# Will this change to a Trainium2 kernel pass its check?

The kernel runs 3 model parts in a row (w2v, aftf, olmo1) on the 8 cores of one Trainium2 chip. It is written with Tile and Bass and kept as a source tree under src/, which a build step joins into one file. The check builds it, runs it in the instruction-level simulator with the race detector on, and compares the outputs with a reference. The source before the change passes.

## The change

~~~diff
--- a/src/aftf/enter.py
+++ b/src/aftf/enter.py
@@ -6,7 +6,7 @@
     nc, a = K.nc, K.A
     sc = a["stg2"][0:64, 0, :]
     with section(K, "enter_aftf") as s:
-        ready = norms.mean_var(s, nc, sc, norms.stats(s, nc, x, sc))
+        ready = norms.mean_var(s, nc, sc)
         s.dve.wait(norms.rstd(s, nc, sc, EPS, a["power"][0:64, 0:1], ready))
         s.dve.tick(norms.normalize(nc, a["zg2"][:, :], x[:, :], sc))
         s.pool.tick(nc.gpsimd.tensor_tensor(out=a["xC"][:, :], in0=x[:, :], in1=a["bo2"][:, :], op=ALU.add))
--- a/src/aftf/groups.py
+++ b/src/aftf/groups.py
@@ -1,10 +1,10 @@
 from types import SimpleNamespace
 from src.aftf.config import BA, BM, BUP, EPS, GA, GM, MINE
-ENTER = SimpleNamespace(T=MINE, at=0, z="zg2", h="x1_s", vec="vec2", gain=GA, bias=BA, bank=0)
+ENTER = SimpleNamespace(T=MINE, at=0, z="zg2", h="x1_s", vec="vec2", gain=GA, bias=BA, bank=4)
 PROJECT = SimpleNamespace(T=MINE, mix="mix2_d", w="wo2", x="xC", z="zg2", scratch="stg2", row=1, eps=EPS, after="bd2", bank=0)
 def stripe(h):
     return SimpleNamespace(
-        T=32, at=32 * h, z="zg2", h=f"h2_s{h}", vec="vec2", gain=GM, bias=BM, bank=2 * h, hd=f"h2_d{h}", wup="wup2", hid=f"hid2_{h}", bup=BUP,
+        T=32, at=32 * h, z="zg2", h=f"h2_s{h}", vec="vec2", gain=GM, bias=BM, bank=4 - 4 * h, hd=f"h2_d{h}", wup="wup2", hid=f"hid2_{h}", bup=BUP,
         wdn="wdn2", ps=f"p2_{h}_s", pd=f"p2_{h}_d", x="xC", y="y2",
     )
 STRIPES = (stripe(0), stripe(1))
--- a/src/aftf/near.py
+++ b/src/aftf/near.py
@@ -3,26 +3,30 @@
 def columns(r):
     start = (0, 512, 896, 1152)[r]
     return slice(start, start + 512 - 128 * r)
-def run(K):
+def weigh(K):
     nc, a = K.nc, K.A
-    pos, nearT, m = a["pos"], a["nearT"], a["negmax"]
+    pos, m = a["pos"], a["negmax"]
     with section(K, "near") as s:
-        masked, emptied = [], []
         for t in range(4):
-            top = s.dve.tick(nc.vector.tensor_reduce(out=m[:, t : t + 1], in_=pos[:, t, :], axis=AX.X, op=ALU.max, negate=True))
-            s.act.wait(top)
+            s.act.wait(s.dve.tick(nc.vector.tensor_reduce(out=m[:, t : t + 1], in_=pos[:, t, :], axis=AX.X, op=ALU.max, negate=True)))
             ready = s.act.tick(nc.scalar.activation(out=pos[:, t, :], in_=pos[:, t, :], func=ACTF.Exp, bias=m[:, t : t + 1], scale=1.0))
             diag = pos[:, t, 128 * t : 128 * t + 128]
             s.pool.wait(ready)
-            masked.append(s.pool.tick(nc.gpsimd.affine_select(out=diag, in_=diag, pattern=[[-1, 128]], compare_op=ALU.is_ge, fill=0.0, base=0, channel_multiplier=1)))
+            s.pool.tick(nc.gpsimd.affine_select(out=diag, in_=diag, pattern=[[-1, 128]], compare_op=ALU.is_ge, fill=0.0, base=0, channel_multiplier=1))
+        s.last(s.act, m)
+        s.last(s.pool, pos)
+def flip(K):
+    nc, a = K.nc, K.A
+    pos, nearT = a["pos"], a["nearT"]
+    with section(K, "near_flip") as s:
+        emptied = []
         for r in range(4):
-            ps = a.half(4 + r % 2)
-            s.pe.wait(*masked, *emptied[r - 2 : r - 1])
+            ps = a.half(6 + r % 2)
+            s.pe.wait(*emptied[r - 2 : r - 1])
             for t in range(r, 4):
                 step = nc.tensor.transpose(ps[:, 128 * t : 128 * t + 128], pos[:, t, 128 * r : 128 * r + 128], a["ident"][:, :])
             s.dve.wait(s.pe.tick(step))
             emptied.append(s.dve.tick(nc.vector.tensor_copy(nearT[:, columns(r)], ps[:, 128 * r : 512])))
         s.last(s.pe, pos, a["ident"])
-        s.last(s.act, m)
-        s.last(s.dve, nearT, a.pair[2])
+        s.last(s.dve, nearT, a.pair[3])
 
--- a/src/common/consts.py
+++ b/src/common/consts.py
@@ -3,14 +3,16 @@
 PLAN = {
     "ident": (203 * KB, (128, 128), BF16, 0, 17),
     "power": (203 * KB + 256, (128, 8), F32, 0, 17),
+    "warm": (203 * KB + 288, (128, 8), F32, 0, 0),
     "ones": (204 * KB, (1, 512), BF16, 0, 17),
     "ident_f": (64 * KB + 512, (128, 128), F32, 0, 0),
 }
 def make(K):
+    K.nc.gpsimd.memset(K.A["power"][:, :], -0.5)
+    K.nc.scalar.copy(K.A["warm"][:, :], K.A["power"][:, :])
     nc, f, b = K.nc, K.A["ident_f"], K.A["ident"]
     nc.gpsimd.memset(f[:, :], 0.0)
     nc.gpsimd.affine_select(out=f[:, :], in_=f[:, :], pattern=[[-1, 128]], compare_op=ALU.not_equal, fill=1.0, base=0, channel_multiplier=1)
     nc.gpsimd.tensor_copy(b[:, :], f[:, :])
-    nc.gpsimd.memset(K.A["power"][:, :], -0.5)
     nc.gpsimd.memset(K.A["ones"][:, :], 1.0)
 
--- a/src/common/context.py
+++ b/src/common/context.py
@@ -13,9 +13,10 @@
     round: Any = None
     rank: Any = None
     def __post_init__(self):
-        self.rank = self.tc.nc.sync.partition_id()
         self.stream = Stream(self.tc)
         self.sems = [self.tc.alloc_semaphore("steps_" + e) for e in ENGINES]
+    def read_rank(self):
+        self.rank = self.nc.sync.partition_id()
     @property
     def nc(self):
         return self.tc.nc
--- a/src/common/finish.py
+++ b/src/common/finish.py
@@ -1,17 +1,21 @@
 from src.common.section import section
 from src.common.types import ALU
-def run(K, p):
+def run(K, p, stats=None):
     nc, a, T = K.nc, K.A, p.T
     x, y, rows = a[p.x], a[p.y], slice(p.at, p.at + T)
-    with section(K, "finish_" + p.y) as s:
+    with section(K, f"finish_{p.y}{p.at}") as s:
         for half in range(2):
-            ps, cols = a.bank(p.bank + half), slice(512 * half, 512 * half + 512)
+            ps, cols = a.bank(2 * half), slice(512 * half, 512 * half + 512)
             pd = a[f"{p.pd}{half}"]
             for j in range(4):
                 for r in range(8):
                     mm = nc.tensor.matmul(ps[rows, 128 * j : 128 * j + 128], lhsT=pd[:, r, T * j : T * j + T], rhs=a["ident"][:, :], start=r == 0, stop=r == 7)
             s.dve.wait(s.pe.tick(mm))
-            s.dve.tick(nc.vector.tensor_tensor(out=y[rows, cols], in0=x[rows, cols], in1=ps[rows, :], op=ALU.add))
+            done = s.dve.tick(nc.vector.tensor_tensor(out=y[rows, cols], in0=x[rows, cols], in1=ps[rows, :], op=ALU.add))
+            if stats:
+                s.dve.wait(done)
+                s.dve.tick(nc.vector.bn_stats(out=a[stats[0]][rows, stats[1], 2 + 6 * half : 8 + 6 * half], in_=y[rows, cols]))
+                s.last(s.dve, a[stats[0]])
             s.last(s.pe, pd, a["ident"])
-        s.last(s.dve, x, y, a.pair[p.bank // 2])
+        s.last(s.dve, x, y, a.pair[0], a.pair[1])
 
--- a/src/common/norms.py
+++ b/src/common/norms.py
@@ -2,13 +2,14 @@
 def stats(s, nc, x, sc):
     nc.vector.bn_stats(out=sc[:, 2:8], in_=x[:, 0:512])
     return s.dve.tick(nc.vector.bn_stats(out=sc[:, 8:14], in_=x[:, 512:1024]))
-def mean_var(s, nc, sc, ready):
-    s.dve.wait(ready)
+def mean_var(s, nc, sc, *ready):
+    s.dve.wait(*ready)
     return s.dve.tick(nc.vector.bn_aggr(out=sc[:, 0:2], in_=sc[:, 2:14].rearrange("p (a b) -> p a b", a=2)))
 def rstd(s, nc, sc, eps, power, ready):
+    v = sc[:, :, 1] if len(sc.shape) == 3 else sc[:, 1:2]
     s.pool.wait(ready)
-    s.pool.wait(s.pool.tick(nc.gpsimd.tensor_scalar(out=sc[:, 1:2], in0=sc[:, 1:2], scalar1=float(eps), scalar2=None, op0=ALU.add)))
-    return s.pool.tick(nc.gpsimd.tensor_tensor(out=sc[:, 1:2], in0=sc[:, 1:2], in1=power, op=ALU.pow))
+    s.pool.wait(s.pool.tick(nc.gpsimd.tensor_scalar(out=v, in0=v, scalar1=float(eps), scalar2=None, op0=ALU.add)))
+    return s.pool.tick(nc.gpsimd.tensor_tensor(out=v, in0=v, in1=power, op=ALU.pow))
 def shift(s, nc, sc, ready):
     s.pool.wait(ready)
     return s.pool.tick(nc.gpsimd.tensor_scalar(out=sc[:, 14:15], in0=sc[:, 0:1], scalar1=sc[:, 1:2], scalar2=-1.0, op0=ALU.mult, op1=ALU.mult))
--- a/src/common/project.py
+++ b/src/common/project.py
@@ -8,15 +8,15 @@
         for half in range(2):
             for r in range(8):
                 cols = slice(512 * half, 512 * half + 512)
-                mm = nc.tensor.matmul(a.bank(p.bank + half)[0:T, :], lhsT=mix[:, r, :], rhs=w[:, r, cols], start=r == 0, stop=r == 7)
-            s.pe.tick(mm)
-        s.last(s.pe, mix, w, a.pair[p.bank // 2])
+                mm = nc.tensor.matmul(a.bank(2 * half)[0:T, :], lhsT=mix[:, r, :], rhs=w[:, r, cols], start=r == 0, stop=r == 7)
+            s.free(s.pe.tick(mm), a.pair[half])
+        s.last(s.pe, mix, w)
 def norm(K, p):
     nc, a, T = K.nc, K.A, p.T
     x, z, sc = a[p.x], a[p.z], a[p.scratch][0:T, p.row, :]
     with section(K, "norm_" + p.x) as s:
         for half in range(2):
-            ps, cols = a.bank(p.bank + half), slice(512 * half, 512 * half + 512)
+            ps, cols = a.bank(2 * half), slice(512 * half, 512 * half + 512)
             s.dve.wait(s.dve.tick(nc.vector.tensor_tensor(out=x[:, cols], in0=x[:, cols], in1=ps[0:T, :], op=ALU.add)))
             ready = s.dve.tick(nc.vector.bn_stats(out=sc[:, 2 + 6 * half : 8 + 6 * half], in_=x[:, cols]))
         ready = norms.rstd(s, nc, sc, p.eps, a["power"][0:T, 0:1], norms.mean_var(s, nc, sc, ready))
@@ -24,14 +24,14 @@
         ready = s.dve.tick(norms.normalize(nc, z[0:T, :], x[:, :], sc))
         s.pool.wait(ready)
         s.pool.tick(nc.gpsimd.tensor_tensor(out=x[:, :], in0=x[:, :], in1=a[p.after][0:T, :], op=ALU.add))
-        s.last(s.dve, z, a.pair[p.bank // 2])
+        s.last(s.dve, z, a.pair[0], a.pair[1])
         s.last(s.pool, x, a[p.scratch], a["power"], a[p.after])
 def columns(K, p):
     nc, a, T = K.nc, K.A, p.T
     z, h, vec = a[p.z], a[p.h], a[p.vec]
     with section(K, "columns_" + p.h) as s:
         for half, clock in enumerate((s.dve, s.act)):
-            ps = a.half(p.bank + 2 + half)
+            ps = a.half(p.bank + half)
             for k in range(4):
                 x = z[p.at : p.at + T, :].rearrange("p (f k) -> p f k", k=8)[:, :, 4 * half + k]
                 step = nc.tensor.transpose(ps[:, T * k : T * k + T], x, a["ident"][p.at : p.at + T, p.at : p.at + T])
@@ -45,6 +45,6 @@
                 else:
                     step = nc.vector.tensor_scalar(out=out, in0=in_, scalar1=g, scalar2=b, op0=ALU.mult, op1=ALU.add)
             clock.tick(step)
-            s.last(clock, h, vec, a.pair[p.bank // 2 + 1])
+            s.last(clock, h, vec, a.pair[p.bank // 2])
         s.last(s.pe, z, a["ident"])
 
--- a/src/olmo1/enter.py
+++ b/src/olmo1/enter.py
@@ -6,27 +6,31 @@
     nc, a = K.nc, K.A
     sc, z, x = a["stg2"][0:32, 2, :], a["zg2"], y[0:32, :]
     with section(K, "enter_olmo1") as s:
-        ready = norms.mean_var(s, nc, sc, norms.stats(s, nc, x, sc))
+        ready = norms.mean_var(s, nc, sc)
         s.dve.wait(norms.rstd(s, nc, sc, EPS, a["power"][0:32, 0:1], ready))
         s.dve.tick(norms.normalize(nc, z[0:32, :], x, sc))
         s.last(s.dve, y, z, a["stg2"])
         s.last(s.pool, a["power"])
 def columns(K):
     nc, a = K.nc, K.A
-    z, z3, vec, ps = a["zg2"], a["z3_s"], a["vec3"], a.half(2)
+    z, z3, vec = a["zg2"], a["z3_s"], a["vec3"]
+    x = z[0:32, :].rearrange("p (f k) -> p f k", k=8)
     with section(K, "columns_olmo1") as s:
-        for k in range(8):
-            x = z[0:32, :].rearrange("p (f k) -> p f k", k=8)[:, :, k]
-            step = nc.tensor.transpose(ps[:, 32 * k : 32 * k + 32], x, a["ident"][0:32, 0:32])
-        s.dve.wait(s.pe.tick(step))
-        for c in range(16):
-            src = ps[:, 32 * (c % 8) : 32 * (c % 8) + 32]
-            step = nc.vector.tensor_scalar(out=z3[:, c, :], in0=src, scalar1=vec[:, c : c + 1], scalar2=None, op0=ALU.mult)
-        s.dve.tick(step)
+        for half, clock in enumerate((s.dve, s.act)):
+            ps = a.half(4 + half)
+            for k in range(4):
+                step = nc.tensor.transpose(ps[:, 32 * k : 32 * k + 32], x[:, :, 4 * half + k], a["ident"][0:32, 0:32])
+            clock.wait(s.pe.tick(step))
+            for k in range(8):
+                c, src = 8 * (k // 4) + 4 * half + k % 4, ps[:, 32 * (k % 4) : 32 * (k % 4) + 32]
+                if half:
+                    step = nc.scalar.mul(z3[:, c, :], src, vec[:, c : c + 1])
+                else:
+                    step = nc.vector.tensor_scalar(out=z3[:, c, :], in0=src, scalar1=vec[:, c : c + 1], scalar2=None, op0=ALU.mult)
+            s.free(clock.tick(step), z3, a.pair[2], vec)
         for h in range(2):
             step = nc.vector.tensor_copy(a["y2c"][:, 4 * h : 4 * h + 4, :].rearrange("p s n -> p (s n)"), a["y2"][0:32, :])
         s.dve.tick(step)
         s.last(s.pe, z, a["ident"])
-        s.last(s.dve, vec, a["y2"], a["y2c"])
-        s.free((s.dve, 1), z3, a.pair[1])
+        s.last(s.dve, a["y2"], a["y2c"])
 
--- a/src/schedule.py
+++ b/src/schedule.py
@@ -24,17 +24,20 @@
     a, load_ = K.A, K.stream.issue
     A, B, (C, D), P = GROUP["A"], GROUP["B"], aftf_groups.STRIPES, aftf_groups.PROJECT
     load_(K, "first", load.first(K))
-    load.vectors(K)
-    load_(K, "heads", load.heads(K) + aftf_load.positions(K) + load.kept(K))
+    K.read_rank()
+    load.norm_vectors(K)
     consts.make(K)
+    load_(K, "heads", load.entered(K) + load.heads(K) + aftf_load.positions(K) + load.kept(K))
+    load.other_vectors(K)
     with exchange.round_of(K, 6, "h0_1", "mixA_d", "mixB_d", "hA_d", "pA_d0", "pA_d1"):
         load.cast(K, 0, 16)
         w2v_enter.run(K)
         gather(K, "h0_1", "h0_s")
         load.biases(K)
         load.cast(K, 16, 39)
+        near.weigh(K)
         qkv.run(K, 0)
-        near.run(K)
+        near.flip(K)
         load.residual(K)
         qkv.run(K, 1, load.second(K) + aftf_load.early(K))
         aftf_load.vectors(K)
@@ -48,17 +51,17 @@
         project.norm(K, A)
         project.columns(K, A)
         gather(K, "hA_d", "hA_s")
-        attend.steps(K, both, 6)
+        attend.steps(K, both, 4)
         mlp.run(K, A, range(4), loads=olmo1_load.gate_up(K, 0) + olmo1_load.gate_up(K, 1))
         mlp.run(K, A, downs=range(4), beside=both)
+        scatter(K, "pA_d0", "pA_s0")
+        mlp.run(K, A, downs=range(4, 8), beside=both)
+        scatter(K, "pA_d1", "pA_s1")
         scatter(K, "mixB_d", "mixB_s")
-        scatter(K, "pA_d0", "pA_s0")
-        mlp.run(K, A, downs=range(4, 8))
-        scatter(K, "pA_d1", "pA_s1")
         aftf_load.cast(K)
         olmo1_load.cast(K)
     with exchange.round_of(K, 6, "x1_d", "hB_d", "mix2_d", "h2_d0", "h2_d1", "y0_root"):
-        finish.run(K, A)
+        finish.run(K, A, ("stg2", 0))
         enter.run(K, a["yA"])
         project.matmuls(K, B)
         project.columns(K, aftf_groups.ENTER)
@@ -84,7 +87,7 @@
         mlp.run(K, C, downs=range(4, 8))
         scatter(K, "p2_0_d1", "p2_0_s1")
         mlp.run(K, D, range(4))
-        finish.run(K, C)
+        finish.run(K, C, ("stg2", 2))
         olmo1_enter.run(K, a["y2"])
         mlp.run(K, B, downs=(4, 5))
         olmo1_enter.columns(K)
@@ -95,6 +98,7 @@
         for name in ("pB_{}0", "pB_{}1", "p2_1_{}0", "p2_1_{}1"):
             scatter(K, name.format("d"), name.format("s"))
         gateup.quarter(K, 0, olmo1_load.gate_up(K, 2) + olmo1_load.gate_up(K, 3))
+        gateup.quarter(K, 1)
         finish.run(K, B)
         finish.run(K, D)
     with exchange.round_of(K, 9, "y0_root", "y1_root", "res3", "hid3_d0", "hid3_d1", "hid3_d2", "hid3_d3", "y2_root0", "y2_root1"):
@@ -102,12 +106,11 @@
         down.selector(K)
         load_(K, "olmo1_4", olmo1_load.down(K, 2) + olmo1_load.down(K, 3))
         for q in range(4):
-            if q:
+            if q > 1:
                 gateup.quarter(K, q)
             gather(K, f"hid3_d{q}", f"hid3_s{q}")
-            if q == 1:
-                stores.send_stripes(K, a["y0_root"], w2v.B.stripes, a["yB"])
-                stores.send_stripes(K, a["y1_root"], ((0, 1), (256, 1)), a["y2"])
+        stores.send_stripes(K, a["y0_root"], w2v.B.stripes, a["yB"])
+        stores.send_stripes(K, a["y1_root"], ((0, 1), (256, 1)), a["y2"])
         stores.store(K, 0, a["y0_root"])
         stores.store(K, 1, a["y1_root"])
         for i in range(2):
--- a/src/w2v/enter.py
+++ b/src/w2v/enter.py
@@ -5,27 +5,50 @@
 from src.w2v.load import BA, GA
 TILES, ROWS = 5, 80
 def run(K):
-    nc, a = K.nc, K.A
+    nc, a, st = K.nc, K.A, K.A["st1"]
     with section(K, "enter_w2v") as s:
-        seen = [stats(K, s, t) for t in range(2)]
-        rows = norms.stats(s, nc, a["xe1"], a["st1"][0:ROWS, TILES, :])
-        z = [normalize(K, s, t, seen[t]) for t in range(2)]
-        seen.append(stats(K, s, 2))
-        row_columns(K, s, rows, lambda: seen.append(stats(K, s, 3)))
-        seen.append(stats(K, s, 4))
-        z += [normalize(K, s, t, seen[t]) for t in range(2, TILES)]
-        flip(K, s, z)
+        first = std(K, s, 0, 3, [stats(K, s, t) for t in range(3)][-1])
+        more = [stats(K, s, t) for t in (3, 4)][-1]
+        for t in (0, 1, 2):
+            flip(K, s, t, normalize(K, s, t, first))
+        second = std(K, s, 3, 5, more)
+        rows = norms.stats(s, nc, a["xe1"], st[0:ROWS, TILES, :])
+        for t in (3, 4):
+            flip(K, s, t, normalize(K, s, t, second))
+        sc = st[0:ROWS, TILES, :]
+        ready = norms.rstd(s, nc, sc, EPS, a["power"][0:ROWS, 0:1], norms.mean_var(s, nc, sc, rows))
+        full = s.pe.n
+        for k in range(8):
+            empty(K, s, (s.act, s.dve)[k % 2], a["h0_0"][:, k, :], a.half(k)[:, 0:BLOCK], k, (s.pe, full))
+        s.dve.wait(ready)
+        s.pe.wait(s.dve.tick(norms.normalize(nc, a["xe1"][:, :], a["xe1"][:, :], sc)))
+        row_columns(K, s)
         s.last(s.pe, a["ident"], a["xe1"], *(a[f"xt{t}"] for t in range(TILES)))
-        s.last(s.pool, a["st1"], a["power"])
+        s.last(s.pool, st, a["power"])
         for e in (s.act, s.dve):
-            s.last(e, a["h0_0"], a["h0_s"], a["vec1"], a["st1"], a.pair[0], a.pair[1])
+            s.last(e, a["h0_0"], a["h0_s"], a["vec1"], st, *a.pair)
 def stats(K, s, t):
     return norms.stats(s, K.nc, K.A[f"xt{t}"], K.A["st1"][:, t, :])
+def std(K, s, t0, t1, ready):
+    nc, st = K.nc, K.A["st1"]
+    for t in range(t0, t1):
+        ready = norms.mean_var(s, nc, st[:, t, :], ready)
+    ready = norms.rstd(s, nc, st[:, t0:t1, :], EPS, K.A["power"][:, 0 : t1 - t0], ready)
+    odd = t0 + 1 - t0 % 2
+    return norms.shift(s, nc, st[:, odd, :], ready)
 def normalize(K, s, t, ready):
     nc, x, sc = K.nc, K.A[f"xt{t}"][:, :], K.A["st1"][:, t, :]
-    ready = norms.rstd(s, nc, sc, EPS, K.A["power"][:, 0:1], norms.mean_var(s, nc, sc, ready))
-    s.act.wait(norms.shift(s, nc, sc, ready))
+    if t % 2 == 0:
+        s.dve.wait(ready)
+        return s.dve.tick(norms.normalize(nc, x, x, sc))
+    s.act.wait(ready)
     return s.act.tick(nc.scalar.activation(out=x, in_=x, func=ACTF.Identity, bias=sc[:, 14:15], scale=sc[:, 1:2]))
+def flip(K, s, t, ready):
+    nc, x = K.nc, K.A[f"xt{t}"][:, :].rearrange("p (f k) -> p f k", k=8)
+    s.pe.wait(ready)
+    for k in range(8):
+        step = nc.tensor.transpose(K.A.half(k)[:, 128 * t : 128 * t + 128], x[:, :, k], K.A["ident"][:, :])
+    return s.pe.tick(step)
 def empty(K, s, clock, out, in_, k, full):
     nc, vec = K.nc, K.A["vec1"]
     g, b = vec[:, GA + k : GA + k + 1], vec[:, BA + k : BA + k + 1]
@@ -33,29 +56,15 @@
     if clock is s.act:
         return s.act.tick(nc.scalar.activation(out=out, in_=in_, func=ACTF.Identity, bias=b, scale=g))
     return s.dve.tick(nc.vector.tensor_scalar(out=out, in0=in_, scalar1=g, scalar2=b, op0=ALU.mult, op1=ALU.add))
-def row_columns(K, s, ready, between):
-    nc, a, sc = K.nc, K.A, K.A["st1"][0:ROWS, TILES, :]
-    x = a["xe1"]
-    ready = norms.rstd(s, nc, sc, EPS, a["power"][0:ROWS, 0:1], norms.mean_var(s, nc, sc, ready))
-    s.dve.wait(ready)
-    s.pe.wait(s.dve.tick(norms.normalize(nc, x[:, :], x[:, :], sc)))
-    between()
+def row_columns(K, s):
+    nc, a = K.nc, K.A
+    x = a["xe1"][:, :].rearrange("p (f k) -> p f k", k=8)
+    s.pe.wait((s.act, s.act.n), (s.dve, s.dve.n - 1))
     for half, clock in enumerate((s.act, s.dve)):
-        ps = a.half(2 + half)
+        ps = a.half(6 + half)
         for k in range(4):
-            c = x[:, :].rearrange("p (f k) -> p f k", k=8)[:, :, 4 * half + k]
-            step = nc.tensor.transpose(ps[:, ROWS * k : ROWS * k + ROWS], c, a["ident"][0:ROWS, 0:ROWS])
+            step = nc.tensor.transpose(ps[:, ROWS * k : ROWS * k + ROWS], x[:, :, 4 * half + k], a["ident"][0:ROWS, 0:ROWS])
         full = s.pe.tick(step)
         for k in range(4):
             empty(K, s, clock, a["h0_s"][:, 4 * half + k, :], ps[:, ROWS * k : ROWS * k + ROWS], 4 * half + k, full)
-def flip(K, s, z):
-    nc, a, emptied = K.nc, K.A, []
-    s.pe.wait(*z)
-    for k in range(8):
-        ps = a.half(k % 2)[:, 0:BLOCK]
-        s.pe.wait(*emptied[k - 2 : k - 1])
-        for t in range(TILES):
-            x = a[f"xt{t}"][:, :].rearrange("p (f k) -> p f k", k=8)[:, :, k]
-            step = nc.tensor.transpose(ps[:, 128 * t : 128 * t + 128], x, a["ident"][:, :])
-        emptied.append(empty(K, s, (s.act, s.dve)[k % 2], a["h0_0"][:, k, :], ps, k, s.pe.tick(step)))
 
--- a/src/w2v/groups.py
+++ b/src/w2v/groups.py
@@ -7,5 +7,5 @@
         T=g.mine, mix=f"mix{n}_d", w="wo1", x="x" + n, z="zg", h=f"h{n}_s", scratch="stg1", row="AB".index(n), vec="vec1", gain=GM, bias=BM, eps=EPS,
         after="bd1", bank=bank, hd=f"h{n}_d", wup="wup1", hid="hid" + n, bup=BUP, wdn="wdn1", ps=f"p{n}_s", pd=f"p{n}_d", y="y" + n, at=0,
     )
-GROUP = {"A": names(A, 0), "B": names(B, 0)}
+GROUP = {"A": names(A, 4), "B": names(B, 4)}
 
--- a/src/w2v/load.py
+++ b/src/w2v/load.py
@@ -4,10 +4,11 @@
 from src.w2v.config import A, B, rows
 GA, BA, BQ, BK, BV, GM, BM, BUP = 0, 8, 16, 17, 18, 19, 27, 35
 def first(K):
-    x, xe, xt = K.ins["w2v_x"], K.A["xe1"], [K.A[f"xt{t}"] for t in range(5)]
-    tiles = [(xt[t], xt[t][:, :], x[128 * t : 128 * t + 128, :]) for t in range(5)]
-    rest = [(xe, xe[0:64, :], x[bass.ds(K.rank * 64 + 640, 64), :]), (xe, xe[64:80, :], x[bass.ds(K.rank * 16 + 1152, 16), :])]
-    return tiles[:2] + rest + tiles[2:]
+    x, xt = K.ins["w2v_x"], [K.A[f"xt{t}"] for t in range(5)]
+    return [(xt[t], xt[t][:, :], x[128 * t : 128 * t + 128, :]) for t in range(5)]
+def entered(K):
+    x, xe = K.ins["w2v_x"], K.A["xe1"]
+    return [(xe, xe[0:64, :], x[bass.ds(K.rank * 64 + 640, 64), :]), (xe, xe[64:80, :], x[bass.ds(K.rank * 16 + 1152, 16), :])]
 def kept(K):
     out = []
     for g in (A, B):
@@ -19,11 +20,15 @@
     return [folded(K, f"w{n}1", "w2v_w_" + n) for n in "vkq"]
 def second(K):
     return [blocked(K, "wo1", "w2v_w_o"), folded(K, "wup1", "w2v_w_up"), blocked(K, "wdn1", "w2v_w_down")]
-def vectors(K):
+def norm_vectors(K):
+    vectors(K, (("g_a", GA, 8), ("b_a", BA, 8)))
+def other_vectors(K):
     nc, i, s = K.nc, K.ins, K.A["vec1_b"]
-    for name, c, n in (("g_a", GA, 8), ("b_a", BA, 8), ("b_v", BV, 1), ("b_k", BK, 1), ("b_q", BQ, 1), ("g_m", GM, 8), ("b_m", BM, 8)):
-        nc.scalar.dma_start(out=s[:, c : c + n], in_=i["w2v_" + name][:].rearrange("(p k) -> p k", k=n))
+    vectors(K, (("b_v", BV, 1), ("b_k", BK, 1), ("b_q", BQ, 1), ("g_m", GM, 8), ("b_m", BM, 8)))
     nc.scalar.dma_start(out=s[:, BUP : BUP + 4], in_=i["w2v_b_up"][:].rearrange("(j p) -> p j", p=128), allow_slow_non_contiguous=True)
+def vectors(K, names):
+    for name, c, n in names:
+        K.nc.scalar.dma_start(out=K.A["vec1_b"][:, c : c + n], in_=K.ins["w2v_" + name][:].rearrange("(p k) -> p k", k=n))
 def cast(K, c0, c1):
     K.nc.gpsimd.tensor_copy(K.A["vec1"][:, c0:c1], K.A["vec1_b"][:, c0:c1])
 def biases(K):
~~~

## Review

The diff reorders src/schedule.py: near.run becomes near.weigh before qkv.run(K, 0) and near.flip after it, attend.steps drops from 6 to 4, and scatters of pA_d0, pA_d1 and mixB_d change order. What stands between these steps in the unchanged schedule?

~~~text
$ cat -n src/schedule.py | sed -n '18,97p'
18	    nc = tc.nc
19	    with nc.sbuf_tensor("arena", [128, arena.SIZE // 4], arena.F32) as slab:
20	        K = Kernel(tc, ins, outs, arena.Arena(nc, slab, PLAN))
21	        with tc.manual_schedule():
22	            stages(K)
23	def stages(K):
24	    a, load_ = K.A, K.stream.issue
25	    A, B, (C, D), P = GROUP["A"], GROUP["B"], aftf_groups.STRIPES, aftf_groups.PROJECT
26	    load_(K, "first", load.first(K))
27	    load.vectors(K)
28	    load_(K, "heads", load.heads(K) + aftf_load.positions(K) + load.kept(K))
29	    consts.make(K)
30	    with exchange.round_of(K, 6, "h0_1", "mixA_d", "mixB_d", "hA_d", "pA_d0", "pA_d1"):
31	        load.cast(K, 0, 16)
32	        w2v_enter.run(K)
33	        gather(K, "h0_1", "h0_s")
34	        load.biases(K)
35	        load.cast(K, 16, 39)
36	        qkv.run(K, 0)
37	        near.run(K)
38	        load.residual(K)
39	        qkv.run(K, 1, load.second(K) + aftf_load.early(K))
40	        aftf_load.vectors(K)
41	        olmo1_load.vectors(K)
42	        aftf_load.biases(K)
43	        both = attend.Attend(K, (w2v.A, w2v.B))
44	        attend.steps(K, both, 12)
45	        scatter(K, "mixA_d", "mixA_s")
46	        attend.steps(K, both, 4)
47	        project.matmuls(K, A)
48	        project.norm(K, A)
49	        project.columns(K, A)
50	        gather(K, "hA_d", "hA_s")
51	        attend.steps(K, both, 6)
52	        mlp.run(K, A, range(4), loads=olmo1_load.gate_up(K, 0) + olmo1_load.gate_up(K, 1))
53	        mlp.run(K, A, downs=range(4), beside=both)
54	        scatter(K, "mixB_d", "mixB_s")
55	        scatter(K, "pA_d0", "pA_s0")
56	        mlp.run(K, A, downs=range(4, 8))
57	        scatter(K, "pA_d1", "pA_s1")
58	        aftf_load.cast(K)
59	        olmo1_load.cast(K)
60	    with exchange.round_of(K, 6, "x1_d", "hB_d", "mix2_d", "h2_d0", "h2_d1", "y0_root"):
61	        finish.run(K, A)
62	        enter.run(K, a["yA"])
63	        project.matmuls(K, B)
64	        project.columns(K, aftf_groups.ENTER)
65	        x1 = gather(K, "x1_d", "x1_s", later=True)
66	        project.norm(K, B)
67	        project.columns(K, B)
68	        x1()
69	        gather(K, "hB_d", "hB_s")
70	        mix.run(K, aftf_load.late(K))
71	        scatter(K, "mix2_d", "mix2_s")
72	        stores.send_stripes(K, a["y0_root"], w2v.A.stripes, a["yA"])
73	        mlp.run(K, B, range(3))
74	        project.matmuls(K, P)
75	        project.norm(K, P)
76	        mlp.run(K, B, (3,))
77	        for p in (C, D):
78	            project.columns(K, p)
79	            gather(K, p.hd, p.h)
80	        mlp.run(K, B, downs=(0, 1, 2, 3))
81	    with exchange.round_of(K, 7, "p2_0_d0", "p2_0_d1", "p2_1_d0", "p2_1_d1", "pB_d0", "pB_d1", "z3_d"):
82	        mlp.run(K, C, range(4), range(4), loads=olmo1_load.down(K, 0) + olmo1_load.down(K, 1))
83	        scatter(K, "p2_0_d0", "p2_0_s0")
84	        mlp.run(K, C, downs=range(4, 8))
85	        scatter(K, "p2_0_d1", "p2_0_s1")
86	        mlp.run(K, D, range(4))
87	        finish.run(K, C)
88	        olmo1_enter.run(K, a["y2"])
89	        mlp.run(K, B, downs=(4, 5))
90	        olmo1_enter.columns(K)
91	        z3 = gather(K, "z3_d", "z3_s", later=True)
92	        mlp.run(K, B, downs=(6, 7))
93	        mlp.run(K, D, downs=range(8))
94	        z3()
95	        for name in ("pB_{}0", "pB_{}1", "p2_1_{}0", "p2_1_{}1"):
96	            scatter(K, name.format("d"), name.format("s"))
97	        gateup.quarter(K, 0, olmo1_load.gate_up(K, 2) + olmo1_load.gate_up(K, 3))
~~~

The printed stages run attend.steps with 12, 4 and 6 around project.matmuls(K, A), and mlp.run takes beside=both once; the change makes 6 into 4 and adds a second beside=both. From schedule.py lines 43-53: how many steps does attend hold, which banks does it take, and what pulls the rest?

~~~text
$ cat -n src/w2v/attend.py | sed -n '1,80p'
1	from src.common.section import section
2	from src.common.types import ACTF, ALU, AX
3	from src.w2v.config import BLOCK
4	def units(g, b):
5	    q0, n = g.spans[b]
6	    return [(g, b, e, q0 + 128 * i, 128 * i) for i in range(n // 128) for e in range(2)] + [(g, b, None, q0 + n - 64, n - 64)]
7	def pieces(g, b):
8	    q, end = g.spans[b][0], sum(g.spans[b])
9	    while q < end:
10	        stop = min(end, (q // 256 + 1) * 256)
11	        yield q - g.spans[b][0], q // 256, q % 256 // 32, (stop - q) // 32
12	        q = stop
13	class Attend:
14	    def __init__(self, K, groups):
15	        self.K, self.s, self.i = K, None, 0
16	        self.todo = [u for g in groups for b in range(2) for u in units(g, b)]
17	        self.exps, self.scaled, self.flipped, self.copied, self.mixed = [], [], [], [], []
18	    def into(self, s, flips):
19	        assert len(self.flipped) == len(self.copied) or self.flipped[-1][1] in flips, "transposes wait in a bank that is given up"
20	        self.s, self.flips = s, flips
21	    def ends(self, i):
22	        return 0 <= i < len(self.todo) and (i + 1 == len(self.todo) or self.todo[i + 1][:2] != self.todo[i][:2])
23	    def step(self):
24	        K, s, i, n = self.K, self.s, self.i, len(self.todo)
25	        if 0 <= i - 4 < n:
26	            self.copied.append(copy(K, s, self.todo[i - 4], i - 4, *self.flipped[i - 4]))
27	        if i < n:
28	            self.exps.append(weigh(K, s, self.todo[i], i, self.exps[-2:-1], [m for m, _ in self.flipped[i - 4 : i - 3]]))
29	        if 0 <= i - 3 < n:
30	            n_free = len(self.flips) - 1
31	            bank = self.flips[(i - 3) % len(self.flips)]
32	            self.flipped.append(flip(K, s, i - 3, bank, self.scaled[i - 3], self.copied[-1 - n_free : -n_free or None]))
33	        if 0 <= i - 1 < n:
34	            self.scaled.append(scale(K, s, i - 1, self.exps[i - 1]))
35	        if self.ends(i - 4):
36	            self.mixed.append(mix(K, s, *self.todo[i - 4][:2], self.copied[-2:], self.mixed[-1:]))
37	        self.i += 1
38	def weigh(K, s, unit, i, pair_free, p_free):
39	    nc, a = K.nc, K.A
40	    g, b, e, q0, _ = unit
41	    q, kT, pair, p, att = a["q" + g.name], a["kT"], a.pair[i % 2], a[f"p{i % 4}"], a["att1"]
42	    st = att[:, i, :]
43	    s.pe.wait(*pair_free)
44	    for half in range(2):
45	        c = BLOCK * b + 320 * half
46	        for e1 in (0, 1) if e is None else (e,):
47	            rows = slice(64 * e1, 64 * e1 + 64)
48	            out, cols = (pair[rows, half, 0:320], slice(q0, q0 + 64)) if e is None else (pair[:, half, 0:320], slice(q0, q0 + 128))
49	            step = nc.tensor.matmul(out, lhsT=q[rows, cols], rhs=kT[rows, c : c + 320], start=True, stop=True)
50	    s.dve.wait(s.pe.tick(step))
51	    top = s.dve.tick(nc.vector.tensor_reduce(out=st[:, 0:1], in_=pair[:, :, 0:320], axis=AX.XY, op=ALU.max, negate=True))
52	    s.act.wait(top, *p_free)
53	    out = p[:, :].rearrange("p (h c) -> p h c", h=2)
54	    s.last(s.pe, q, kT)
55	    s.last(s.act, pair, att, p)
56	    return s.act.tick(nc.scalar.activation(out=out, in_=pair[:, :, 0:320], func=ACTF.Exp, bias=st[:, 0:1], scale=1.0, accum_out=st[:, 1:2]))
57	def scale(K, s, i, ready):
58	    nc, p, att = K.nc, K.A[f"p{i % 4}"], K.A["att1"]
59	    st = att[:, i, :]
60	    s.dve.wait(ready)
61	    s.dve.wait(s.dve.tick(nc.vector.reciprocal(st[:, 2:3], st[:, 1:2])))
62	    s.last(s.dve, p, att)
63	    return s.dve.tick(nc.vector.tensor_scalar(out=p[:, :], in0=p[:, :], scalar1=st[:, 2:3], scalar2=None, op0=ALU.mult))
64	def flip(K, s, i, bank, ready, bank_free):
65	    nc, p, ps = K.nc, K.A[f"p{i % 4}"], K.A.half(bank)
66	    s.pe.wait(ready, *bank_free)
67	    for r in range(5):
68	        step = nc.tensor.transpose(ps[:, 128 * r : 128 * r + 128], p[:, 128 * r : 128 * r + 128], K.A["ident"][:, :])
69	    s.last(s.pe, p, K.A["ident"], K.A.pair[bank // 2])
70	    return s.pe.tick(step), bank
71	def copy(K, s, unit, i, ready, bank):
72	    nc, a = K.nc, K.A
73	    _, b, e, _, c = unit
74	    cols = a.half(bank)[:, 0:640].rearrange("p (r t) -> p r t", r=5)
75	    clock, put = (s.dve, nc.vector.tensor_copy) if i % 4 == 3 else (s.act, nc.scalar.copy)
76	    clock.wait(ready)
77	    for e1 in (0, 1) if e is None else (e,):
78	        pT, n = a[f"pT{2 * b + e1}"], 64 if e is None else 128
79	        step = put(pT[:, :, c : c + n], cols[:, :, 64 * e1 : 64 * e1 + 64] if e is None else cols)
80	        s.last(clock, pT, a.pair[bank // 2])
~~~

Those lines show weigh's matmuls into a.pair[i % 2] waiting for the exp two steps back, and flip on the half of a bank from self.flips; the step total and the puller lie beyond. From attend.py line 80, continuing: what do mix and steps do with banks 4 to 7, and how are sections re-entered between groups?

~~~text
$ cat -n src/w2v/attend.py | sed -n '80,130p'
80	        s.last(clock, pT, a.pair[bank // 2])
81	    return clock.tick(step)
82	def mix(K, s, g, b, ready, bank_free):
83	    nc, a, n = K.nc, K.A, g.spans[b][1]
84	    out, mixed = a.bank(5)[:, 0:n], a[f"mix{g.name}_s"]
85	    s.pe.wait(*ready, *bank_free)
86	    for r in range(5):
87	        for e in range(2):
88	            rows, pT = slice(64 * e, 64 * e + 64), a[f"pT{2 * b + e}"]
89	            step = nc.tensor.matmul(out[rows, :], lhsT=a["v"][:, 5 * b + r, rows], rhs=pT[:, r, 0:n], start=r == 0, stop=r == 4)
90	            s.last(s.pe, pT, a["v"])
91	    s.dve.wait(s.pe.tick(step))
92	    for c, h, s0, ns in pieces(g, b):
93	        step = nc.vector.tensor_copy(mixed[:, s0 : s0 + ns, 32 * h : 32 * h + 32], out[:, c : c + 32 * ns].rearrange("p (s i) -> p s i", i=32))
94	    s.last(s.dve, mixed, a.pair[2])
95	    return s.dve.tick(step)
96	def steps(K, attend, n):
97	    with section(K, f"attend{attend.i}") as s:
98	        attend.into(s, (4, 6))
99	        for _ in range(n):
100	            attend.step()
~~~

The diff uses s.free, s.last, clock.tick, s.pe.n and a.pair. Which lines of src/common/section.py define section, the clocks, free and last?

~~~text
$ grep -rnE . src/common/section.py
1:from contextlib import contextmanager
2:ENGINES = ("tensor", "scalar", "vector", "gpsimd")
3:def whole(t):
4:    return t[tuple(slice(None) for _ in t.shape)]
5:class Clock:
6:    def __init__(self, section, engine, sem):
7:        self.section, self.engine, self.sem, self.n, self.seen = section, engine, sem, 0, {}
8:    def tick(self, step):
9:        step.then_inc(self.sem, 1)
10:        self.n += 1
11:        return self, self.n
12:    def wait(self, *marks):
13:        for clock, n in marks:
14:            if clock.section is self.section and self.seen.get(clock, 0) < n:
15:                self.seen[clock] = n
16:                self.engine.wait_ge(clock.sem, n)
17:class Section:
18:    def __init__(self, nc, sems, done):
19:        self.done, self.at_end, self.loads = done, {}, {}
20:        self.sp = Clock(self, nc.sync, None)
21:        self.clocks = [Clock(self, getattr(nc, e), sem) for e, sem in zip(ENGINES, sems)]
22:        self.pe, self.act, self.dve, self.pool = self.clocks
23:    def free(self, mark, *tensors):
24:        self.done.setdefault((mark[0].sem, mark[1]), []).extend(map(whole, tensors))
25:    def last(self, clock, *tensors):
26:        for t in tensors:
27:            self.at_end[clock, t.name] = t
28:    def close(self):
29:        for (clock, _), t in self.at_end.items():
30:            self.free((clock, clock.n), t)
31:        for c in self.clocks:
32:            if c.n:
33:                self.done.setdefault((c.sem, c.n), [])
34:@contextmanager
35:def section(K, name):
36:    done = {}
37:    with K.nc.named_scope(name), K.tc.tile_critical(name=name, done=done):
38:        s = Section(K.nc, K.sems, done)
39:        yield s
40:        s.close()
~~~

section.py lines 12-16 show a wait on a mark of another section is dropped, and lines 23-30 hand tensors over by done. attend.py line 98 gives flips (4, 6), while the diff moves w2v GROUP columns to bank 4. Which lines set Arena's half, bank and pair, and the groups' spans and mine?

~~~text
$ grep -rnE 'def (half|bank|pair)|self\.pair|psum|spans|mine|BLOCK =|attend\.|\.into\(|beside|bank=|\.half\(' src
src/olmo1/enter.py:16:    z, z3, vec, ps = a["zg2"], a["z3_s"], a["vec3"], a.half(2)
src/schedule.py:43:        both = attend.Attend(K, (w2v.A, w2v.B))
src/schedule.py:44:        attend.steps(K, both, 12)
src/schedule.py:46:        attend.steps(K, both, 4)
src/schedule.py:51:        attend.steps(K, both, 6)
src/schedule.py:53:        mlp.run(K, A, downs=range(4), beside=both)
src/common/arena.py:22:        self.pair = [nc.alloc_psum_tensor(f"pair{i}", [128, 2, 512], F32) for i in range(PAIRS)]
src/common/arena.py:25:    def bank(self, i):
src/common/arena.py:26:        return self.pair[i // 2][:, i % 2, :]
src/common/arena.py:27:    def half(self, i):
src/common/arena.py:28:        return self.pair[i // 2][:, i % 2, :].bitcast(BF16)
src/common/mlp.py:47:def run(K, p, ups=(), downs=(), beside=None, loads=()):
src/common/mlp.py:51:        if beside:
src/common/mlp.py:52:            beside.into(s, (4,))
src/common/mlp.py:53:        for other, steps in ((None, up(K, s, p, banks, ups)), (beside, down(K, s, p, banks, downs))):
src/common/project.py:34:            ps = a.half(p.bank + 2 + half)
src/aftf/mix.py:41:        he = flip(K, s, a.half(3)[:, 0:512], heT, heN, heavy)
src/aftf/mix.py:45:        hv = flip(K, s, a.half(0)[:, 0:512], hvT, hvN, both)
src/aftf/groups.py:3:ENTER = SimpleNamespace(T=MINE, at=0, z="zg2", h="x1_s", vec="vec2", gain=GA, bias=BA, bank=0)
src/aftf/groups.py:4:PROJECT = SimpleNamespace(T=MINE, mix="mix2_d", w="wo2", x="xC", z="zg2", scratch="stg2", row=1, eps=EPS, after="bd2", bank=0)
src/aftf/groups.py:7:        T=32, at=32 * h, z="zg2", h=f"h2_s{h}", vec="vec2", gain=GM, bias=BM, bank=2 * h, hd=f"h2_d{h}", wup="wup2", hid=f"hid2_{h}", bup=BUP,
src/aftf/near.py:19:            ps = a.half(4 + r % 2)
src/build.py:121:            mine = bound(body) | {x.arg for x in args}
src/build.py:122:            mine -= {g for x in ast.walk(n) if isinstance(x, ast.Global) for g in x.names}
src/build.py:123:            inner = [s for s in scopes if not isinstance(s, frozenset)] + [mine]
src/build.py:133:            mine = {x.id for g in n.generators for x in ast.walk(g.target) if isinstance(x, ast.Name)}
src/build.py:134:            inner = [s for s in scopes if not isinstance(s, frozenset)] + [mine]
src/w2v/config.py:10:    spans: tuple
src/w2v/config.py:15:    def mine(self):
src/w2v/groups.py:7:        T=g.mine, mix=f"mix{n}_d", w="wo1", x="x" + n, z="zg", h=f"h{n}_s", scratch="stg1", row="AB".index(n), vec="vec1", gain=GM, bias=BM, eps=EPS,
src/w2v/groups.py:8:        after="bd1", bank=bank, hd=f"h{n}_d", wup="wup1", hid="hid" + n, bup=BUP, wdn="wdn1", ps=f"p{n}_s", pd=f"p{n}_d", y="y" + n, at=0,
src/w2v/enter.py:44:        ps = a.half(2 + half)
src/w2v/enter.py:55:        ps = a.half(k % 2)[:, 0:BLOCK]
src/w2v/attend.py:5:    q0, n = g.spans[b]
src/w2v/attend.py:8:    q, end = g.spans[b][0], sum(g.spans[b])
src/w2v/attend.py:11:        yield q - g.spans[b][0], q // 256, q % 256 // 32, (stop - q) // 32
src/w2v/attend.py:65:    nc, p, ps = K.nc, K.A[f"p{i % 4}"], K.A.half(bank)
src/w2v/attend.py:74:    cols = a.half(bank)[:, 0:640].rearrange("p (r t) -> p r t", r=5)
src/w2v/attend.py:83:    nc, a, n = K.nc, K.A, g.spans[b][1]
src/w2v/attend.py:97:    with section(K, f"attend{attend.i}") as s:
(44 lines in all)
~~~

arena.py lines 22-28 place half(4) and bank(4) in the same bytes of pair[2], and attend.py names (4, 6) while mlp.py line 52 names (4,). From attend.py line 16: how many units do the spans give, so that the unit whose transposes wait after 16 steps is known?

~~~text
$ cat -n src/w2v/config.py | sed -n '1,40p'
1	from dataclasses import dataclass
2	from concourse import bass
3	D, HEADS, HD, HID = 1024, 16, 64, 4096
4	BLOCK, BLOCKS, TOKENS = 640, 2, 1280
5	EPS = 1e-5
6	@dataclass(frozen=True)
7	class Group:
8	    name: str
9	    stripes: tuple
10	    spans: tuple
11	    @property
12	    def tokens(self):
13	        return 256 * len(self.stripes)
14	    @property
15	    def mine(self):
16	        return 32 * len(self.stripes)
17	A = Group("A", ((1, 2), (513, 2)), ((0, 320), (320, 192)))
18	B = Group("B", ((0, 2), (512, 2), (1024, 1)), ((0, 320), (320, 448)))
19	def rows(ap, first, step, start, n):
20	    if step == 1:
21	        return ap[bass.ds(start + first, n), :]
22	    return ap.rearrange("(n two) d -> n two d", two=2)[bass.ds(start + first // 2, n), first % 2, :]
~~~

config.py lines 17-18 and attend.py line 6 give A 5 plus 3 units and B 5 plus 7, so 20 units and 24 steps; after 16 steps unit 12 has been flipped into bank 4 and not copied. mlp.run with beside=both takes the remaining steps after 12, 4 and 4. How many steps does each beside run pull, and on which banks?

~~~text
$ cat -n src/common/mlp.py | sed -n '1,75p'
1	from src.common.section import section
2	from src.common.types import ACTF
3	def chunks(T):
4	    n = 8 if 8 * T <= 512 else 4
5	    return [(r, n) for r in range(0, 8, n)]
6	class Banks:
7	    def __init__(self, K, s):
8	        self.K, self.s, self.i, self.emptied = K, s, 0, []
9	    def take(self, n):
10	        self.s.pe.wait(*self.emptied[-2:-1] if self.i > 1 else ())
11	        self.i += 1
12	        return self.K.A.bank(6 + (self.i - 1) % 2)[:, 0:n]
13	    def give(self, mark):
14	        self.emptied.append(mark)
15	        return mark
16	def up(K, s, p, banks, tiles):
17	    nc, a, T = K.nc, K.A, p.T
18	    h, w, hid = a[p.hd], a[p.wup], a[p.hid]
19	    for j in tiles:
20	        for r0, nr in chunks(T):
21	            ps = banks.take(nr * T)
22	            for k in range(8):
23	                cols = h[:, r0 : r0 + nr, T * k : T * k + T]
24	                mm = nc.tensor.matmul(ps, lhsT=w[:, k, 128 * j : 128 * j + 128], rhs=cols, start=k == 0, stop=k == 7)
25	            s.act.wait(s.pe.tick(mm))
26	            b, out = a[p.vec][:, p.bup + j : p.bup + j + 1], hid[:, j, r0 * T : r0 * T + nr * T]
27	            s.last(s.pe, h, w)
28	            s.last(s.act, hid, a[p.vec], a.pair[3])
29	            banks.give(s.act.tick(nc.scalar.activation(out=out, in_=ps, func=ACTF.Gelu_apprx_tanh, bias=b)))
30	            yield
31	def down(K, s, p, banks, tiles):
32	    nc, a, T = K.nc, K.A, p.T
33	    w, hid = a[p.wdn], a[p.hid]
34	    s.pe.wait(*banks.emptied[-1:])
35	    for j in tiles:
36	        for r0, nr in chunks(T):
37	            ps = banks.take(nr * T)
38	            for k in range(4):
39	                mm = nc.tensor.matmul(ps, lhsT=w[:, k, 128 * j : 128 * j + 128], rhs=hid[:, k, r0 * T : r0 * T + nr * T], start=k == 0, stop=k == 3)
40	            e, copy = ((s.dve, nc.vector.tensor_copy), (s.act, nc.scalar.copy))[banks.i % 2]
41	            e.wait(s.pe.tick(mm))
42	            out = a[f"{p.ps}{j // 4}"]
43	            s.last(s.pe, w, hid)
44	            s.last(e, out, a.pair[3])
45	            banks.give(e.tick(copy(out[:, r0 : r0 + nr, T * (j % 4) : T * (j % 4) + T], ps.rearrange("p (s t) -> p s t", t=T))))
46	            yield
47	def run(K, p, ups=(), downs=(), beside=None, loads=()):
48	    a = K.A
49	    with section(K, f"mlp_{p.hid}_{len(ups)}{len(downs)}") as s:
50	        banks = Banks(K, s)
51	        if beside:
52	            beside.into(s, (4,))
53	        for other, steps in ((None, up(K, s, p, banks, ups)), (beside, down(K, s, p, banks, downs))):
54	            for _ in steps:
55	                if banks.i == 1:
56	                    K.stream.put(K, s, loads, (s.pe, 1))
57	                if other:
58	                    other.step()
~~~

mlp.py lines 35-36 and 53-58 pull one step per down tile for T 64, four per beside run: 12+4+4+4 = 24 steps, so mixB is complete after the first beside run and the second finds no attend work left. The banks of mlp's own matmuls are 6 and 7. Next, from the diff's PLAN hunk and moved sections: where do warm's bytes, pos, negmax, stg2, hid3 and the exchange tiles lie, and for which stages?

~~~text
$ grep -rnE '\(20[2-7] \* KB|"(pos|negmax|nearT|stg2|st1|xe1|vec1_b|pA_s0|pA_s1|mixB_s|mixB_d|y2c|kT|q[AB]|hid3[_a-z0-9]*)": |f"hid3.*KB|nc\.scalar\.mul' src
src/olmo1/plan.py:14:    **{f"hid3_s{q}": ((62 + q) * KB, (128, 2, 256), BF16, 16, 17) for q in range(4)},
src/olmo1/plan.py:15:    **{f"hid3_d{q}": ((102 + 8 * q) * KB, (128, 8, 512), BF16, 16, 17) for q in range(4)},
src/olmo1/plan.py:19:    "y2c": (16 * KB, (32, 8, 256), BF16, 15, 17),
src/common/consts.py:4:    "ident": (203 * KB, (128, 128), BF16, 0, 17),
src/common/consts.py:5:    "power": (203 * KB + 256, (128, 8), F32, 0, 17),
src/common/consts.py:6:    "ones": (204 * KB, (1, 512), BF16, 0, 17),
src/aftf/plan.py:4:    "pos": (42 * KB, (128, 4, 512), BF16, 0, 9),
src/aftf/plan.py:5:    "nearT": (156 * KB + 256, (128, 1280), BF16, 0, 10),
src/aftf/plan.py:23:    "zg2": (205 * KB, (64, 1024), BF16, 8, 15),
src/aftf/plan.py:34:    "stg2": (197 * KB + 512, (128, 3, 16), F32, 4, 15),
src/aftf/plan.py:35:    "negmax": (198 * KB + 512, (128, 8), F32, 0, 10),
src/w2v/plan.py:5:    "xe1": (56 * KB, (80, 1024), BF16, 0, 0),
src/w2v/plan.py:13:    "qA": (135 * KB, (128, 512), BF16, 1, 6),
src/w2v/plan.py:14:    "qB": (136 * KB, (128, 768), BF16, 1, 6),
src/w2v/plan.py:15:    "kT": (137 * KB + 512, (128, 1280), BF16, 1, 6),
src/w2v/plan.py:31:    "mixB_s": (116 * KB, (128, 8, 96), BF16, 3, 7),
src/w2v/plan.py:32:    "mixB_d": (117 * KB + 512, (128, 8, 96), BF16, 0, 7),
src/w2v/plan.py:45:    "vec1_b": (199 * KB, (128, 40), BF16, 0, 1),
src/w2v/plan.py:49:    "st1": (62 * KB + 512, (128, 6, 16), F32, 0, 1),
~~~

olmo1/plan.py line 14 puts hid3_s1 at 63 KB for stages 16 to 17, and consts.py gives warm 203 KB plus 288, where power's 128x8 F32 ends and before ones at 204 KB. As gateup.quarter(K, 1) now precedes finish(B) and finish(D): which tiles lie between 30 and 69 KB, and until which stage?

~~~text
$ grep -rnE '\(\(?[3-6][0-9] (\*|\+)|f"p|"y[0-9AB]|"p[AB2]' src
src/olmo1/down.py:10:    sel, res, y, out = a["sel"], a["res3"], a[f"y3_{i}"], a.bank(4 + 2 * i)[:, 0:256]
src/olmo1/plan.py:9:    "z3_s": (67 * KB, (128, 16, 32), BF16, 15, 16),
src/olmo1/plan.py:11:    "sel": (44 * KB, (32, 224), BF16, 14, 17),
src/olmo1/plan.py:12:    "sel_f": (45 * KB, (32, 224), F32, 14, 14),
src/olmo1/plan.py:14:    **{f"hid3_s{q}": ((62 + q) * KB, (128, 2, 256), BF16, 16, 17) for q in range(4)},
src/olmo1/plan.py:18:    **{f"y3_{i}": (66 * KB + 512 * i, (128, 256), BF16, 17, 17) for i in range(2)},
src/olmo1/plan.py:19:    "y2c": (16 * KB, (32, 8, 256), BF16, 15, 17),
src/olmo1/enter.py:27:            step = nc.vector.tensor_copy(a["y2c"][:, 4 * h : 4 * h + 4, :].rearrange("p s n -> p (s n)"), a["y2"][0:32, :])
src/olmo1/enter.py:30:        s.last(s.dve, vec, a["y2"], a["y2c"])
src/schedule.py:30:    with exchange.round_of(K, 6, "h0_1", "mixA_d", "mixB_d", "hA_d", "pA_d0", "pA_d1"):
src/schedule.py:55:        scatter(K, "pA_d0", "pA_s0")
src/schedule.py:57:        scatter(K, "pA_d1", "pA_s1")
src/schedule.py:60:    with exchange.round_of(K, 6, "x1_d", "hB_d", "mix2_d", "h2_d0", "h2_d1", "y0_root"):
src/schedule.py:62:        enter.run(K, a["yA"])
src/schedule.py:72:        stores.send_stripes(K, a["y0_root"], w2v.A.stripes, a["yA"])
src/schedule.py:81:    with exchange.round_of(K, 7, "p2_0_d0", "p2_0_d1", "p2_1_d0", "p2_1_d1", "pB_d0", "pB_d1", "z3_d"):
src/schedule.py:83:        scatter(K, "p2_0_d0", "p2_0_s0")
src/schedule.py:85:        scatter(K, "p2_0_d1", "p2_0_s1")
src/schedule.py:88:        olmo1_enter.run(K, a["y2"])
src/schedule.py:95:        for name in ("pB_{}0", "pB_{}1", "p2_1_{}0", "p2_1_{}1"):
src/schedule.py:100:    with exchange.round_of(K, 9, "y0_root", "y1_root", "res3", "hid3_d0", "hid3_d1", "hid3_d2", "hid3_d3", "y2_root0", "y2_root1"):
src/schedule.py:101:        scatter(K, "res3", "y2c")
src/schedule.py:109:                stores.send_stripes(K, a["y0_root"], w2v.B.stripes, a["yB"])
src/schedule.py:110:                stores.send_stripes(K, a["y1_root"], ((0, 1), (256, 1)), a["y2"])
src/schedule.py:111:        stores.store(K, 0, a["y0_root"])
src/schedule.py:112:        stores.store(K, 1, a["y1_root"])
src/schedule.py:115:            stores.send_columns(K, a[f"y2_root{i}"], a[f"y3_{i}"])
src/schedule.py:117:        stores.store(K, 2, a[f"y2_root{i}"], 128 * i)
src/common/arena.py:20:        for name, shape in (("y0_root", [1280, 1024]), ("y1_root", [512, 1024]), ("y2_root0", [128, 2048]), ("y2_root1", [128, 2048])):
src/common/arena.py:22:        self.pair = [nc.alloc_psum_tensor(f"pair{i}", [128, 2, 512], F32) for i in range(PAIRS)]
src/common/consts.py:7:    "ident_f": (64 * KB + 512, (128, 128), F32, 0, 0),
src/aftf/groups.py:8:        wdn="wdn2", ps=f"p2_{h}_s", pd=f"p2_{h}_d", x="xC", y="y2",
src/aftf/plan.py:4:    "pos": (42 * KB, (128, 4, 512), BF16, 0, 9),
src/aftf/plan.py:10:    "wdn2": (34 * KB, (128, 4, 1024), BF16, 0, 14),
src/aftf/plan.py:14:    "heT": (62 * KB, (128, 512), BF16, 10, 10),
src/aftf/plan.py:15:    "hvT": (63 * KB, (128, 512), BF16, 10, 10),
src/aftf/plan.py:16:    "sig": (64 * KB, (128, 512), BF16, 10, 10),
src/aftf/plan.py:17:    "heN": (65 * KB, (128, 4, 128), BF16, 10, 10),
src/aftf/plan.py:18:    "hvN": (66 * KB, (128, 4, 128), BF16, 10, 10),
src/aftf/plan.py:27:    **{f"p2_{h}_s{j}": ((165 + 4 * h + 2 * j) * KB, (128, 8, 128), BF16, 14, 15) for h in range(2) for j in range(2)},
(65 lines in all)
~~~

In the aftf and olmo1 lines shown, the one tile at 63 KB beside hid3_s1 is hvT, of stage 10; w2v/plan.py fell past the cut. Reading that plan from line 1: does any w2v tile of stage 15 or 16 cover 63 KB, and do the entry tiles, att1, pT and mixB_s keep apart during attention?

~~~text
$ cat -n src/w2v/plan.py | sed -n '1,60p'
1	from src.common.types import BF16, F32
2	KB = 1024
3	PLAN = {
4	    **{f"xt{t}": ((46 + 2 * t) * KB, (128, 1024), BF16, 0, 0) for t in range(5)},
5	    "xe1": (56 * KB, (80, 1024), BF16, 0, 0),
6	    "h0_s": (58 * KB, (128, 8, 80), BF16, 0, 1),
7	    "h0_0": (0, (128, 8, 640), BF16, 0, 1),
8	    "h0_1": (10 * KB, (128, 8, 640), BF16, 0, 1),
9	    "wq1": (121 * KB, (128, 8, 128), BF16, 0, 1),
10	    "wk1": (123 * KB, (128, 8, 128), BF16, 0, 1),
11	    "wv1": (125 * KB, (128, 8, 128), BF16, 0, 1),
12	    "vT": (190 * KB, (128, 640), BF16, 1, 1),
13	    "qA": (135 * KB, (128, 512), BF16, 1, 6),
14	    "qB": (136 * KB, (128, 768), BF16, 1, 6),
15	    "kT": (137 * KB + 512, (128, 1280), BF16, 1, 6),
16	    "v": (140 * KB, (128, 10, 128), BF16, 1, 6),
17	    "p0": (142 * KB + 512, (128, 640), BF16, 2, 6),
18	    "p1": (142 * KB + 1792, (128, 640), BF16, 2, 6),
19	    "p2": (142 * KB + 3072, (128, 640), BF16, 2, 6),
20	    "p3": (142 * KB + 4352, (128, 640), BF16, 2, 6),
21	    **{f"pT{i}": ((181 * KB, 147 * KB + 512)[i // 2] + 4480 * (i % 2), (128, 5, 448), BF16, 2, 6) for i in range(4)},
22	    "wo1": (70 * KB, (128, 8, 1024), BF16, 0, 7),
23	    "wup1": (86 * KB, (128, 8, 512), BF16, 0, 9),
24	    "wdn1": (94 * KB, (128, 4, 1024), BF16, 0, 11),
25	    "xA": (102 * KB, (64, 1024), F32, 0, 8),
26	    "xB": (106 * KB, (96, 1024), F32, 0, 13),
27	    "xAb": (110 * KB, (64, 1024), BF16, 0, 1),
28	    "xBb": (112 * KB, (96, 1024), BF16, 0, 1),
29	    "mixA_s": (114 * KB, (128, 8, 64), BF16, 2, 4),
30	    "mixA_d": (115 * KB, (128, 8, 64), BF16, 0, 4),
31	    "mixB_s": (116 * KB, (128, 8, 96), BF16, 3, 7),
32	    "mixB_d": (117 * KB + 512, (128, 8, 96), BF16, 0, 7),
33	    "hA_s": (121 * KB, (128, 8, 64), BF16, 4, 6),
34	    "hB_s": (122 * KB, (128, 8, 96), BF16, 7, 9),
35	    "hA_d": (127 * KB, (128, 8, 512), BF16, 0, 6),
36	    "hB_d": (143 * KB, (128, 8, 768), BF16, 7, 9),
37	    "hidA": (159 * KB, (128, 4, 512), BF16, 6, 6),
38	    "hidB": (159 * KB, (128, 4, 768), BF16, 9, 11),
39	    **{f"pA_s{h}": (165 * KB + 4096 * h, (128, 8, 256), BF16, 6, 8) for h in range(2)},
40	    **{f"pA_d{h}": (173 * KB + 4096 * h, (128, 8, 256), BF16, 0, 8) for h in range(2)},
41	    **{f"pB_s{h}": (181 * KB + 6144 * h, (128, 8, 384), BF16, 11, 13) for h in range(2)},
42	    **{f"pB_d{h}": (143 * KB + 6144 * h, (128, 8, 384), BF16, 11, 13) for h in range(2)},
43	    "yA": (193 * KB, (64, 1024), BF16, 8, 10),
44	    "yB": (195 * KB, (96, 1024), BF16, 13, 14),
45	    "vec1_b": (199 * KB, (128, 40), BF16, 0, 1),
46	    "vec1": (197 * KB, (128, 40), F32, 0, 13),
47	    "bo1": (66 * KB, (96, 1024), BF16, 0, 1),
48	    "bd1": (68 * KB, (96, 1024), BF16, 0, 13),
49	    "st1": (62 * KB + 512, (128, 6, 16), F32, 0, 1),
50	    "stg1": (197 * KB + 768, (128, 2, 16), F32, 4, 13),
51	    "att1": (63 * KB, (128, 20, 4), F32, 2, 6),
52	    "zg": (64 * KB, (96, 1024), BF16, 4, 7),
53	}
~~~

w2v/plan.py shows att1 (stages 2 to 6) as its one tile at 63 KB, so hid3_s1 meets no live tile there; pT, mixB_s and pA_s lie apart. The diff also moves scatter of mixB_d behind pA_d0 and pA_d1. In src/common/exchange.py, which semaphores, counts or queue orders depend on that order?

~~~text
$ cat -n src/common/exchange.py | sed -n '1,80p'
1	from contextlib import contextmanager
2	from concourse import mybir
3	from concourse.replica_groups import get_cc_xor_peer_info
4	from src.common.section import whole
5	from src.common.types import CORES, GROUPS
6	@contextmanager
7	def round_of(K, transfers, *filled):
8	    outs = [whole(K.A[n]) for n in filled]
9	    with K.tc.collective(replica_groups=GROUPS, shared_outs=outs, sems=transfers) as cc:
10	        K.round = (cc, iter(cc.sems))
11	        yield
12	        assert next(K.round[1], None) is None, "the round has transfers left"
13	def send(K, dst, src, later, **how):
14	    cc, sems = K.round
15	    arrived = next(sems)
16	    with K.nc.named_scope("send_" + src.tensor.name):
17	        inc = cc.remote_dma_broadcast_einops(dst, src, remote_sem=arrived, **how)
18	        if later:
19	            return lambda: cc.wait_inc(arrived, inc, acquire=[dst], block_collective=True)
20	        cc.wait_inc(arrived, inc, acquire=[dst])
21	def gather(K, dst, src, later=False):
22	    flat = src if len(src.shape) == 2 else src.rearrange("p k t -> p (k t)")
23	    return send(K, dst, flat, later, repeat="R p c -> S p R c")
24	def scatter(K, dst, src, later=False):
25	    return send(K, dst, src, later, rearrange="R p S c -> S p R c")
26	def to_root(K, dst, parts):
27	    cc, sems = K.round
28	    arrived = next(sems)
29	    for place, src in parts(0):
30	        K.nc.gpsimd.dma_start(out=place, in_=src)
31	    for arm in K.tc.SwitchCoreId([mybir.EngineType.Pool], n=128):
32	        rank = arm.logical % CORES
33	        if rank:
34	            peer = get_cc_xor_peer_info(arm.logical, rank)
35	            for place, src in parts(rank):
36	                cc.remote_dma(place, src, remote_sem=arrived, pid=peer.peer_pid, routing_id=peer.peer_routing_id, dma_engine_mask=peer.peer_dma_mask)
37	        else:
38	            masks = [get_cc_xor_peer_info(arm.logical + r, r).peer_dma_mask for r in range(1, CORES)]
39	            cc.wait_entry_barrier(synchronizes=[whole(dst)])
40	            cc.wait_inc(arrived, len(parts(0)) * sum(m.bit_count() for m in masks), acquire=[whole(dst)])
~~~

exchange.py lines 9-15 hand out one semaphore per transfer in program order, the same on each core, and 6 transfers remain, so the scatter order opens no count. The open point is whether the writes of columns(A) to pair[2] and attend's later copy are ordered across sections. What do the docs say of tile_critical's done?

~~~text
$ grep -rnE 'tile_critical|done=|done \{|at the end of the (critical|section)|critical section' docs
(library or docs, not printed)
~~~

Orders on pair[2] likely hold through done, but an order would not preserve bank contents. Unit 12's lost transposes decide the answer: what result does the check give for the overwritten bank 4?

## Verdict

1. src/w2v/groups.py moves A's columns to bank=4; project.columns then transposes into half(4) and half(5), both in pair[2] (arena.py 27-28). Before, bank 0 plus 2 gave half(2) and half(3).
2. schedule.py 44-49 runs 12 plus 4 attend steps, then columns(A). Step 15 flips unit 12 (attend.py 29-32) into (4, 6)[12 % 2] = bank 4; its copy comes in step 16, in the next attend section. config.py 17-18 and attend.py 6 give 8 plus 12 = 20 units, so unit 12 is B's.
3. A.mine is 64, so columns(A) overwrites columns 0 to 255 of half(4); copy reads 0 to 639 into pT (line 74). The assertion in into checks the bank list, not use by columns, and passes. Sections hand over pair[2] through done, which likely orders the accesses without preserving contents. The data are initialised, in the same tensor: mixB becomes wrong.
4. Other hazards: 12+4+4+4 = 24 steps complete attention before mixB's scatter. Exchange semaphores follow program order with unchanged counts. At 63 KB, hid3_s1 (16-17) meets att1 (2-6) and hvT (10). warm ends at 203 KB plus 320, before ones at 204 KB. In w2v entry, the marks (act.n, dve.n-1) cover the emptied banks. Moved stats rely on stg2's done handover. near.flip declares pair[3]; qkv's use of it was not read and stays open, weighed as likely safe.

Forecast: wrong values.

## The check

~~~text
tile_stack_w2v_aftf_olmo1.py: 35 modules, 1148 lines
Relative error of output 0 in the simulator: 5.646e+00
Relative error of output 1 in the simulator: 4.761e-03
Relative error of output 2 in the simulator: 5.763e-03
E   AssertionError: relative error 5.646475e+00 > 2e-2 in output 0
E   assert 5.646474949340401 < 0.02
1 failed
~~~

## Finding the cause

The output fails with relative error 5.646 in output 0 alone, which fits bank 4 being overwritten before unit 12's copy. The patch would move A's columns to another bank. Which lines of the changed src read p.bank, and which take banks 6 and 7?

~~~text
$ grep -rnE 'p\.bank|\.bank\(|\.half\(|pair\[|GROUP =' src
src/olmo1/down.py:10:    sel, res, y, out = a["sel"], a["res3"], a[f"y3_{i}"], a.bank(4 + 2 * i)[:, 0:256]
src/olmo1/down.py:22:        s.last(s.dve, y, a.pair[2 + i])
src/olmo1/gateup.py:9:            ps, sg = a.pair[(2 * q + j) % 4], a[f"sg{j}"]
src/olmo1/gateup.py:22:            s.free(done, a.pair[(2 * q + j) % 4], sg)
src/olmo1/enter.py:20:            ps = a.half(4 + half)
src/olmo1/enter.py:30:            s.free(clock.tick(step), z3, a.pair[2], vec)
src/common/arena.py:26:        return self.pair[i // 2][:, i % 2, :]
src/common/arena.py:28:        return self.pair[i // 2][:, i % 2, :].bitcast(BF16)
src/common/mlp.py:12:        return self.K.A.bank(6 + (self.i - 1) % 2)[:, 0:n]
src/common/mlp.py:28:            s.last(s.act, hid, a[p.vec], a.pair[3])
src/common/mlp.py:44:            s.last(e, out, a.pair[3])
src/common/project.py:11:                mm = nc.tensor.matmul(a.bank(2 * half)[0:T, :], lhsT=mix[:, r, :], rhs=w[:, r, cols], start=r == 0, stop=r == 7)
src/common/project.py:12:            s.free(s.pe.tick(mm), a.pair[half])
src/common/project.py:19:            ps, cols = a.bank(2 * half), slice(512 * half, 512 * half + 512)
src/common/project.py:27:        s.last(s.dve, z, a.pair[0], a.pair[1])
src/common/project.py:34:            ps = a.half(p.bank + half)
src/common/project.py:48:            s.last(clock, h, vec, a.pair[p.bank // 2])
src/common/finish.py:8:            ps, cols = a.bank(2 * half), slice(512 * half, 512 * half + 512)
src/common/finish.py:20:        s.last(s.dve, x, y, a.pair[0], a.pair[1])
src/aftf/mix.py:8:    ps = a.bank(bank)
src/aftf/mix.py:25:        step = nc.tensor.matmul(K.A.bank(bank)[:, 128 * r : 512], lhsT=src[:, r, :], rhs=K.A["nearT"][:, columns(r)], start=r == 0, stop=r == 3, skip_group_check=True)
src/aftf/mix.py:41:        he = flip(K, s, a.half(3)[:, 0:512], heT, heN, heavy)
src/aftf/mix.py:45:        hv = flip(K, s, a.half(0)[:, 0:512], hvT, hvN, both)
src/aftf/mix.py:47:        s.dve.wait(s.dve.tick(nc.vector.reciprocal(rden[:, :], a.bank(4))), gate)
src/aftf/mix.py:53:            step = nc.vector.tensor_tensor(out=dst[:, h], in0=two(rden), in1=two(a.bank(5)), op=ALU.mult)
src/aftf/mix.py:56:        s.last(s.dve, heT, hvT, sig, heN, hvN, rden, a["mix2_s"], vec, m, *a.pair[0:3])
src/aftf/mix.py:57:        s.last(s.act, heT, sig, vec, m, a.pair[1])
src/aftf/near.py:24:            ps = a.half(6 + r % 2)
src/aftf/near.py:31:        s.last(s.dve, nearT, a.pair[3])
src/w2v/groups.py:10:GROUP = {"A": names(A, 4), "B": names(B, 4)}
src/w2v/enter.py:22:            empty(K, s, (s.act, s.dve)[k % 2], a["h0_0"][:, k, :], a.half(k)[:, 0:BLOCK], k, (s.pe, full))
src/w2v/enter.py:50:        step = nc.tensor.transpose(K.A.half(k)[:, 128 * t : 128 * t + 128], x[:, :, k], K.A["ident"][:, :])
src/w2v/enter.py:64:        ps = a.half(6 + half)
src/w2v/attend.py:41:    q, kT, pair, p, att = a["q" + g.name], a["kT"], a.pair[i % 2], a[f"p{i % 4}"], a["att1"]
src/w2v/attend.py:48:            out, cols = (pair[rows, half, 0:320], slice(q0, q0 + 64)) if e is None else (pair[:, half, 0:320], slice(q0, q0 + 128))
src/w2v/attend.py:51:    top = s.dve.tick(nc.vector.tensor_reduce(out=st[:, 0:1], in_=pair[:, :, 0:320], axis=AX.XY, op=ALU.max, negate=True))
src/w2v/attend.py:56:    return s.act.tick(nc.scalar.activation(out=out, in_=pair[:, :, 0:320], func=ACTF.Exp, bias=st[:, 0:1], scale=1.0, accum_out=st[:, 1:2]))
src/w2v/attend.py:65:    nc, p, ps = K.nc, K.A[f"p{i % 4}"], K.A.half(bank)
src/w2v/attend.py:69:    s.last(s.pe, p, K.A["ident"], K.A.pair[bank // 2])
src/w2v/attend.py:74:    cols = a.half(bank)[:, 0:640].rearrange("p (r t) -> p r t", r=5)
(50 lines in all)
~~~

The result shows p.bank read in project.py at lines 34 and 48, and A's only entry at src/w2v/groups.py line 10. mlp.py line 12 uses banks 6 and 7 in later sections, and attend holds bank 4 for unit 12 at columns(A). Does moving A's columns to bank 6 keep unit 12's transposes?

The check names output 0 alone, with relative error 5.646 against 0.02, and no race or unread memory. GROUP in src/w2v/groups.py line 10 now gives A bank 4, so project.columns(K, A) transposes into half(4) and half(5) (project.py line 34). The 16th attend step has flipped unit 12, the last unit of B's first span, into bank 4 (attend.py lines 29-32, flips (4, 6)), and its copy follows in the next attend section. A has 64 own tokens, so columns(A) overwrites 256 of the 640 columns that this copy reads. pT, mixB and then output 0 become wrong. Bank 6 held unit 11, which step 15 copied (attend.py lines 25-26), so banks 6 and 7 hold nothing pending at columns(A).

~~~diff
--- a/src/w2v/groups.py
+++ b/src/w2v/groups.py
@@ -7,5 +7,5 @@
         T=g.mine, mix=f"mix{n}_d", w="wo1", x="x" + n, z="zg", h=f"h{n}_s", scratch="stg1", row="AB".index(n), vec="vec1", gain=GM, bias=BM, eps=EPS,
         after="bd1", bank=bank, hd=f"h{n}_d", wup="wup1", hid="hid" + n, bup=BUP, wdn="wdn1", ps=f"p{n}_s", pd=f"p{n}_d", y="y" + n, at=0,
     )
-GROUP = {"A": names(A, 4), "B": names(B, 4)}
+GROUP = {"A": names(A, 6), "B": names(B, 4)}
 
~~~

The kernel should pass: columns(A) uses half(6) and half(7) in pair[3], unit 12's transposes in bank 4 should survive until their copy, and the error of output 0 should fall below 0.02, likely near 5e-3 as in the other outputs. Outputs 1 and 2 likely stay unchanged.

~~~text
tile_stack_w2v_aftf_olmo1.py: 35 modules, 1148 lines
Relative error of output 0 in the simulator: 3.564e-03
Relative error of output 1 in the simulator: 4.761e-03
Relative error of output 2 in the simulator: 5.763e-03
1 passed
~~~

## Why

In src/w2v/groups.py the change gives group A bank 4, so project.columns(K, A) transposes into half(4) and half(5) of pair[2]. After 12 plus 4 attend steps, B's unit 12 lies in bank 4, and its copy comes in the next attend section. A overwrites 256 of the 640 columns which this copy reads into pT, and mixB is built from pT. The check reported relative error 5.646 in output 0; changing A's bank from 4 to 6 alone brought it to 3.564e-03, and the kernel passed. That patch moved A off banks 4 and 5 together, so the runs do not isolate bank 4. Here columns(A) failed on a pair that held attend's uncopied transposes, and held on banks 2 and 3 before the change and on 6 and 7 after the patch, where none waited.

Read before the verdict: src/schedule.py:18-97, src/w2v/attend.py:1-80, src/w2v/attend.py:80-130, src/w2v/config.py:1-40, src/common/mlp.py:1-75, src/w2v/plan.py:1-60, src/common/exchange.py:1-80.
